# Will this change to a Trainium2 kernel pass its check?

The kernel runs 3 model parts in a row (fnetb, mingru, cerebras) on the 8 cores of one Trainium2 chip. It is written with Tile and Bass and kept as a source tree under src/, which a build step joins into one file. The check builds it, runs it in the instruction-level simulator with the race detector on, and compares the outputs with a reference. The source before the change passes.

## The change

~~~diff
--- a/src/cerebras/mix.py
+++ b/src/cerebras/mix.py
@@ -3,10 +3,10 @@
 from src.cerebras.spread import SLOTS, weight_left
 from src.common.env import ACT, ALU, P
 from src.common.turns import turn_blocks
-def weighted_sum(env, head, bank):
-    values, spread = env.get("values", "spread_p")
+def weighted_sum(env, head):
+    values, spread = env.get("values"), env.get("spread_p")[head]
     quads = SLOTS[head] // 4
-    ps = env.arena.bank("mix", bank, [P])
+    ps = env.arena.bank("mix", head, [P])
     for q in range(quads):
         for j in range(4):
             for group in range(4):
@@ -14,18 +14,16 @@
                 env.nc.tensor.matmul(ps[group * 32 : (group + 1) * 32, :], weight_left(spread, head, group, q, j),
                                      values[quad // QUADS][:, quad % QUADS, j, :], start=q == 0 and j == 0,
                                      stop=q == quads - 1 and j == 3)
-    return ps
+    env.live.setdefault("sums", {})[head] = ps
 def mix(env):
     nc, take = env.nc, env.arena.take
-    v, new, inverse = env.get("v", "new_weights", "inverse")
+    v, new, inverse, sums = env.get("v", "new_weights", "inverse", "sums")
     out, turned, every = take("cerebras.mix"), take("cerebras.mix_turned"), take("cerebras.all_mix")
     parity = env.consts.parity(nc.vector)
     with env.exchange.open(every[:]) as port:
         for head in range(2):
-            ps = weighted_sum(env, head, 2 + head)
-            nc.vector.scalar_tensor_tensor(v[:, head, :], v[:, head, :], new[head][:], ps[:], ALU.mult, ALU.add)
-            nc.scalar.activation(out[:, head, :], v[:, head, :], ACT.Copy, scale=inverse[head][:])
-        for head in range(2):
+            nc.vector.scalar_tensor_tensor(v[:, head, :], v[:, head, :], new[head][:], sums[head][:], ALU.mult, ALU.add)
+            nc.vector.tensor_scalar(out[:, head, :], v[:, head, :], inverse[head][:], None, ALU.mult)
             t = turn_blocks(env, 6 + head, [out[:, head, :]])
             if head == 0:
                 nc.vector.tensor_copy(turned[:, bass.ds(parity * 64, P)], t[:, 0, :])
--- a/src/cerebras/norms.py
+++ b/src/cerebras/norms.py
@@ -23,7 +23,7 @@
     x = env.get("all_x2")[:].rearrange("p r n -> p (r n)")
     normed, h = take("cerebras.normed_m"), take("cerebras.h_m")
     cols = [slice(i * 384, (i + 1) * 384) for i in range(4)]
-    moments, rstd = mean_and_rstd(env, [x[:, c] for c in cols], EPS)
+    moments, rstd = mean_and_rstd(env, [x[:, c] for c in cols], EPS, mark="x2")
     center(env, [normed[:, c] for c in cols], [x[:, c] for c in cols], moments, rstd)
     turn_out(env, normed[:], [h[:, m, :] for m in range(BLOCKS)], 0, "cerebras_g_m", "cerebras_b_m")
     env.put(cerebras_h_m=h)
--- a/src/cerebras/out_proj.py
+++ b/src/cerebras/out_proj.py
@@ -12,7 +12,7 @@
         accumulate(env, ps[:], [(heads[:, h * P : (h + 1) * P], w_o[:, h, :]) for h in range(HEADS)])
         add_rows(env, ps[:], env.consts.row("cerebras_b_o"))
         own = x[:, bass.ds((env.consts.number(nc.vector) % 4) * COLS, COLS)]
-        nc.vector.tensor_tensor(short[:], ps[:], own, ALU.add)
+        env.marks.set("mix", nc.vector.tensor_tensor(short[:], ps[:], own, ALU.add))
         port.all_gather(short[:])
         nc.vector.tensor_tensor(x2[:], ps[:], own, ALU.add)
         nc.gpsimd.tensor_tensor(x2[:], x2[:], env.get("bias_down")[:], ALU.add)
--- a/src/cerebras/plan.py
+++ b/src/cerebras/plan.py
@@ -13,7 +13,8 @@
     "w_up": ("wa", 18432, [4, CORE_HIDDEN], BF16, BLOCKS // 4),
     "w_down": ("wa", 0, [2, WIDTH], BF16, HIDDEN_BLOCKS // 2),
     "spread_q": ("wb", 0, [6144], BF16),
-    "spread_p": ("wb", 12288, [6144], BF16),
+    "spread_p0": ("wb", 12288, [4096], BF16),
+    "spread_p1": ("wb", 20480, [2048], BF16),
     "w_o": ("wb", 24576, [BLOCKS, COLS], BF16),
     "head_bias": ("const", 6144, [2, 2], F32),
     "head_rows": ("const", 6176, [2, 128], BF16),
@@ -24,7 +25,7 @@
     "v": ("act", 4096, [2, 128], F32),
     "scratch": ("act", 5120, [128], F32),
     "h": ("act", 6144, [2, BLOCKS, 128], BF16),
-    "weights": ("act", 12288, [2, 4, 4, 32], BF16),
+    "weights": ("act", 12288, [4, 4, 32], BF16, 2),
     "mix": ("act", 14336, [2, 128], BF16),
     "mix_turned": ("act", 14848, [COLS], BF16),
     "all_mix": ("act", 15360, [8, COLS], BF16),
--- a/src/cerebras/scores.py
+++ b/src/cerebras/scores.py
@@ -1,26 +1,23 @@
 from src.cerebras.spread import SLOTS, left, spread_query_view
 from src.common.env import ALU, P
 def clear_spread(env):
-    spread_q, spread_p = env.arena.take("cerebras.spread_q"), env.arena.take("cerebras.spread_p")
-    env.nc.vector.memset(spread_q[:], 0.0)
-    env.nc.vector.memset(spread_p[:], 0.0)
+    spread_q, spread_p = env.arena.take("cerebras.spread_q"), [env.arena.take(f"cerebras.spread_p{i}") for i in range(2)]
+    for tile in (spread_q, *spread_p):
+        env.nc.vector.memset(tile[:], 0.0)
     env.put(spread_q=spread_q, spread_p=spread_p)
 def spread_query(env):
     q, spread = env.get("q", "spread_q")
     for head in range(2):
         own = q[:, head, :].rearrange("p (g c) -> p g c", g=4)[:, :, : SLOTS[head]]
         env.nc.vector.tensor_copy(spread_query_view(spread, head), own)
-def scores(env):
+def scores(env, head):
     keys, spread = env.get("keys", "spread_q")
-    out = []
-    for head in range(2):
-        ps = env.arena.bank("scores", 2 + head, [P])
-        for slot in range(SLOTS[head]):
-            for group in range(4):
-                env.nc.tensor.matmul(ps[group * 32 : (group + 1) * 32, :], left(spread, head, group, slot),
-                                     keys[head][:, group * SLOTS[head] + slot, :], start=slot == 0, stop=slot == SLOTS[head] - 1)
-        out.append(ps)
-    env.put(scores=out)
+    ps = env.arena.bank("scores", 2 + head, [P])
+    for slot in range(SLOTS[head]):
+        for group in range(4):
+            env.nc.tensor.matmul(ps[group * 32 : (group + 1) * 32, :], left(spread, head, group, slot),
+                                 keys[head][:, group * SLOTS[head] + slot, :], start=slot == 0, stop=slot == SLOTS[head] - 1)
+    env.live.setdefault("scores", {})[head] = ps
 def new_scores(env):
     nc = env.nc
     q, k = env.get("q", "k")
@@ -29,7 +26,7 @@
     for head in range(2):
         ps = env.arena.bank("new", 6 + head, [P])
         nc.tensor.matmul(ps[:], q[:, head, :], k[:, head, :], start=True, stop=True)
-        score = env.arena.small("new_score", [1])
+        score = env.arena.small(f"new_score_{head}", [1])
         nc.vector.scalar_tensor_tensor(scratch[:], ps[:], 1.0, env.consts.ident32[:], ALU.mult, ALU.mult, accum_out=score[:])
         out.append(score)
     env.put(new_scores=out)
--- a/src/cerebras/softmax.py
+++ b/src/cerebras/softmax.py
@@ -1,32 +1,30 @@
 from src.cerebras.spread import SLOTS, spread_weight_view
 from src.common.env import ACT, ALU, BF16, P
-def softmax(env):
-    nc, small = env.nc, env.arena.small
-    scores, new = env.get("scores", "new_scores")
-    weights = env.arena.take("cerebras.weights")
-    new_weights, inverse = [], []
-    for head in range(2):
-        peak, fresh, total = small("peak", [1]), small("fresh", [1]), small("total", [1])
-        nc.vector.reduce_max(peak[:], scores[head][:], axis=env.axis_x)
-        nc.vector.tensor_scalar(peak[:], peak[:], new[head][:], -1.0, ALU.max, ALU.mult)
-        fourfold = scores[head][:].rearrange("p (i j) -> p j i", j=4).unsqueeze(2).broadcast_to([P, 4, 4, 32])
-        nc.scalar.activation(weights[:, head], fourfold, ACT.Exp, bias=peak[:], accum_out=total[:])
-        nc.scalar.activation(fresh[:], new[head][:], ACT.Exp, bias=peak[:])
-        nc.vector.scalar_tensor_tensor(total[:], total[:], 0.25, fresh[:], ALU.mult, ALU.add)
-        nc.vector.reciprocal(total[:], total[:])
-        new_weights.append(fresh)
-        inverse.append(total)
-    env.put(weights=weights, new_weights=new_weights, inverse=inverse)
-def spread_weights(env):
+def softmax(env, head):
     nc = env.nc
-    weights, spread = env.get("weights", "spread_p")
-    for head in range(2):
-        turned = env.arena.bank("weights", 4 + head, [4, P], BF16)
-        for j in range(4):
-            nc.tensor.transpose(turned[:, j, :], weights[:, head, j].rearrange("p d i -> p (d i)"), env.consts.ident[:])
-        n = SLOTS[head]
-        for s in range(4):
-            own = turned[s * 32 : (s + 1) * 32].rearrange("p j (g c) -> p g c j", g=4)[:, :, s:n:4, :]
-            out = spread_weight_view(spread, head, s)
-            nc.vector.tensor_copy(out, own) if s % 2 else nc.scalar.activation(out, own, ACT.Copy)
+    small = lambda name: env.arena.small(f"{name}_{head}", [1])
+    scores, new = env.get("scores")[head], env.get("new_scores")[head]
+    if head == 0:
+        env.put(weights=[env.arena.take("cerebras.weights", i) for i in range(2)], new_weights={}, inverse={})
+    weights = env.get("weights")[head]
+    peak, fresh, total = small("peak"), small("fresh"), small("total")
+    nc.vector.reduce_max(peak[:], scores[:], axis=env.axis_x)
+    nc.vector.tensor_scalar(peak[:], peak[:], new[:], -1.0, ALU.max, ALU.mult)
+    fourfold = scores[:].rearrange("p (i j) -> p j i", j=4).unsqueeze(2).broadcast_to([P, 4, 4, 32])
+    nc.scalar.activation(weights[:], fourfold, ACT.Exp, bias=peak[:], accum_out=total[:])
+    nc.scalar.activation(fresh[:], new[:], ACT.Exp, bias=peak[:])
+    nc.vector.scalar_tensor_tensor(total[:], total[:], 0.25, fresh[:], ALU.mult, ALU.add)
+    nc.vector.reciprocal(total[:], total[:])
+    env.get("new_weights")[head] = fresh
+    env.get("inverse")[head] = total
+def spread_weights(env, head):
+    nc = env.nc
+    weights, spread = env.get("weights")[head], env.get("spread_p")[head]
+    turned = env.arena.bank("weights", 4 + head, [4, P], BF16)
+    for j in range(4):
+        nc.tensor.transpose(turned[:, j, :], weights[:, j].rearrange("p d i -> p (d i)"), env.consts.ident[:])
+    for s in range(4):
+        own = turned[s * 32 : (s + 1) * 32].rearrange("p j (g c) -> p g c j", g=4)[:, :, s : SLOTS[head] : 4, :]
+        out = spread_weight_view(spread, head, s)
+        nc.scalar.activation(out, own, ACT.Copy) if head else nc.vector.tensor_copy(out, own)
 
--- a/src/cerebras/spread.py
+++ b/src/cerebras/spread.py
@@ -10,10 +10,10 @@
     return tile[:, at : at + 32]
 def spread_weight_view(tile, head, s):
     quads = SLOTS[head] // 4
-    first = tile[s * 32 : (s + 1) * 32, START[head] + s : START[head] + s + 1]
+    first = tile[s * 32 : (s + 1) * 32, s : s + 1]
     partitions = list(first.ap)[0]
     return bass.AP(first.tensor, first.offset, [list(partitions), [quads * 128, 4], [132, quads], [32, 4]])
 def weight_left(tile, head, group, quad, j):
-    at = START[head] + ((group * (SLOTS[head] // 4) + quad) * 4 + j) * 32
+    at = ((group * (SLOTS[head] // 4) + quad) * 4 + j) * 32
     return tile[:, at : at + 32]
 
--- a/src/common/consts.py
+++ b/src/common/consts.py
@@ -2,14 +2,15 @@
 from concourse import bass
 from concourse.masks import make_identity
 from src.common.env import BF16, CORES, F32, P
-from src.common.vectors import COLUMNS, EARLY_ROWS, ROWS, count, load_vectors
+from src.common.vectors import COLUMNS, EARLY_ROWS, FIRST_COLUMNS, ROWS, count, load_vectors
 BEFORE, NOT_BEFORE, ODD, EVEN = 0, 3, 6, 7
 PLAN = {
     "ident": ("const", 0, [P], BF16),
     "ident32": ("const", 256, [P], F32),
     "ones": ("const", 768, [P], BF16),
     "place_row": ("const", 1024, [9], F32),
-    "columns": ("const", 1088, [count(COLUMNS)], F32),
+    "columns_a": ("const", 1088, [count(COLUMNS[:FIRST_COLUMNS])], F32),
+    "columns_b": ("const", 1152, [count(COLUMNS[FIRST_COLUMNS:])], F32),
     "rows": ("const", 1536, [sum(n for _, n in ROWS)], BF16),
     "minus_half": ("const", 7520, [1], F32),
     "place_short": ("const", 7552, [9], BF16),
@@ -40,9 +41,9 @@
         self.load_place()
         self.vectors = load_vectors(env, nc.scalar)
     def column(self, name, block=0, n=1):
-        first, size = self.vectors.where[name]
+        columns, first, size = self.vectors.where[name]
         assert block + n <= size
-        return self.vectors.columns[:, first + block : first + block + n]
+        return columns[:, first + block : first + block + n]
     def row(self, name, first=0, n=None):
         rows, start, size = self.vectors.where[name]
         n = size - first if n is None else n
--- /dev/null
+++ b/src/common/tables.py
@@ -0,0 +1,4 @@
+def load_table(env, function):
+    spot = env.arena.small("table", [1])
+    env.nc.scalar.activation(spot[:], env.consts.ident32[:, 0:1], function)
+
--- a/src/common/turns.py
+++ b/src/common/turns.py
@@ -9,17 +9,15 @@
 def turn_out(env, row, outs, bank, gain, bias=None):
     nc, column = env.nc, env.consts.column
     blocks = len(outs)
-    half = (blocks + 1) // 2
-    for start in (0, half):
-        part = range(start, min(start + half, blocks))
-        turned = turn_blocks(env, bank + start // half, [row[:, every(blocks, m)] for m in part])
-        for m in part:
-            scale, shift = column(gain, m), column(bias, m) if bias else None
-            source = turned[:, m - start, :]
-            if m % 2:
-                nc.scalar.activation(outs[m], source, ACT.Identity, bias=shift if bias else 0.0, scale=scale)
-            elif bias:
-                nc.vector.tensor_scalar(outs[m], source, scale, shift, ALU.mult, ALU.add)
-            else:
-                nc.vector.tensor_scalar(outs[m], source, scale, None, ALU.mult)
+    turned = [env.arena.bank("turn", bank + i, [(blocks + 1) // 2, P], BF16) for i in range(2)]
+    for m, out in enumerate(outs):
+        source = turned[m % 2][:, m // 2, :]
+        nc.tensor.transpose(source, row[:, every(blocks, m)], env.consts.ident[:])
+        scale, shift = column(gain, m), column(bias, m) if bias else None
+        if m % 2:
+            nc.scalar.activation(out, source, ACT.Identity, bias=shift if bias else 0.0, scale=scale)
+        elif bias:
+            nc.vector.tensor_scalar(out, source, scale, shift, ALU.mult, ALU.add)
+        else:
+            nc.vector.tensor_scalar(out, source, scale, None, ALU.mult)
 
--- a/src/common/vectors.py
+++ b/src/common/vectors.py
@@ -1,5 +1,5 @@
 from types import SimpleNamespace
-from src.common.env import BF16, P
+from src.common.env import ACT, BF16, P
 from src.common.products import every
 COLUMNS = (
     ("fnetb_g_a0", 6), ("fnetb_b_a0", 6), ("fnetb_b_m0up", 12),
@@ -12,6 +12,7 @@
 )
 HEADS = ("cerebras_b_q", "cerebras_b_k")
 EARLY_ROWS = (("fnetb_g_b0", 768), ("fnetb_b_b0", 768))
+FIRST_COLUMNS = 2
 def count(columns):
     return sum(n for _, n in columns)
 def load_vectors(env, engine):
@@ -31,19 +32,20 @@
     with env.tc.tile_critical(done={(sem, 16 * len(loads)): [tile[:] for tile in (*tiles, heads)]}):
         for out, in_ in loads:
             engine.dma_start(out=out, in_=in_).then_inc(sem, 16)
-    return SimpleNamespace(where=where, heads=heads, columns=None)
-def spread_columns(env, bank):
+    return SimpleNamespace(where=where, heads=heads)
+def spread_columns(env, bank, first, last):
     nc, v = env.nc, env.consts.vectors
-    ps = env.arena.bank("columns", bank, [count(COLUMNS)])
+    total = count(COLUMNS[first:last])
+    ps = env.arena.bank("columns", bank, [total])
+    tile = env.arena.take("const.columns_a" if first == 0 else "const.columns_b")
     at = 0
-    for name, n in COLUMNS:
-        row, start, size = v.where[name]
-        v.where[name] = (at, n)
+    for name, n in COLUMNS[first:last]:
+        row, begin, size = v.where[name]
         for k in range(n):
-            nc.tensor.matmul(ps[:, at + k : at + k + 1], row[:, start:][:, every(n, k, 0, size)], env.consts.ones[:, :1], start=True, stop=True)
+            nc.tensor.matmul(ps[:, at + k : at + k + 1], row[:, begin:][:, every(n, k, 0, size)], env.consts.ones[:, :1], start=True, stop=True)
+        v.where[name] = (tile, at, n)
         at += n
-    v.columns = env.arena.take("const.columns")
-    nc.vector.tensor_copy(v.columns[:], ps[:])
+    nc.vector.tensor_copy(tile[:], ps[:])
 def turn_heads(env, bank):
     turned = env.arena.bank("heads", bank, [2, 3], dtype=BF16)
     env.nc.tensor.transpose(turned[:].rearrange("p v h -> p (v h)"), env.consts.vectors.heads[:], env.consts.ident[:6, :6])
@@ -55,5 +57,5 @@
     for first in range(0, n, step):
         ps = env.arena.bank("spread_row", bank, [step])
         nc.tensor.matmul(ps[:], env.consts.ones[:], env.consts.row(name, first, step), start=True, stop=True)
-        nc.vector.tensor_copy(out[:, first : first + step], ps[:])
+        nc.scalar.activation(out[:, first : first + step], ps[:], ACT.Copy)
 
--- a/src/fnetb/block.py
+++ b/src/fnetb/block.py
@@ -9,7 +9,9 @@
     for i, (f, slots) in enumerate(own_first(HIDDEN_BLOCKS, OWN_FIRST)):
         ps = env.arena.bank("up", i % 4, [slots.stop - slots.start, P])
         accumulate(env, ps[:], [(w_up[k][:, every(HIDDEN_BLOCKS, f)], x1[:, slots, k * P : (k + 1) * P]) for k in range(BLOCKS)])
-        nc.scalar.activation(hidden[:, f, slots, :], ps[:], ACT.Gelu_apprx_tanh, bias=c.column("fnetb_b_m0up", f))
+        done = nc.scalar.activation(hidden[:, f, slots, :], ps[:], ACT.Gelu_apprx_tanh, bias=c.column("fnetb_b_m0up", f))
+        if i == OWN_FIRST:
+            env.marks.set("x1", done)
     env.put(hidden=hidden)
 def down(env):
     x1, hidden, w_down = env.get("x1", "hidden", "fnetb_w_down")
--- a/src/mingru/block.py
+++ b/src/mingru/block.py
@@ -13,7 +13,9 @@
             accumulate(env, ps[-1][:], [(w[k][:, every(HIDDEN_BLOCKS, f)], h[:, slots, k * P : (k + 1) * P]) for k in range(BLOCKS)])
         out = hidden[:, f, slots, :]
         nc.scalar.activation(out, ps[0][:], ACT.Silu)
-        nc.vector.tensor_tensor(out, ps[1][:], out, ALU.mult)
+        gated = nc.vector.tensor_tensor(out, ps[1][:], out, ALU.mult)
+        if i == OWN_FIRST:
+            env.marks.set("h_m", gated)
     env.put(hidden=hidden)
 def down(env):
     x1, hidden, w_down = env.get("mingru_x1", "hidden", "mingru_w_down")
--- a/src/mingru/recurrence.py
+++ b/src/mingru/recurrence.py
@@ -27,7 +27,9 @@
             nc.scalar.activation(k, gate[:, 0, :], ACT.Tanh, bias=bias[:, c : c + 1], scale=0.5)
             nc.gpsimd.tensor_scalar(f, k, -0.5, 0.5, ALU.mult, ALU.add)
             nc.gpsimd.tensor_scalar(k, k, 0.5, 0.5, ALU.mult, ALU.add)
-            nc.vector.scalar_tensor_tensor(f, update[:, 0, :], consts.column("mingru_b_u", c), f, ALU.add, ALU.mult)
+            gated = nc.vector.scalar_tensor_tensor(f, update[:, 0, :], consts.column("mingru_b_u", c), f, ALU.add, ALU.mult)
+            if (slot, c) == (OTHER, 0):
+                env.marks.set("h", gated)
             if before:
                 scans(*before)
             before = (c, slot)
--- a/src/schedule.py
+++ b/src/schedule.py
@@ -3,13 +3,15 @@
 from src.cerebras import norms as cerebras_norms
 from src.cerebras.cache import load_keys, load_values, turn_keys
 from src.cerebras.hand_over import hand_over
-from src.cerebras.mix import mix
+from src.cerebras.mix import mix, weighted_sum
 from src.cerebras.out_proj import out_proj as cerebras_out
 from src.cerebras.qkv import key, query, value
 from src.cerebras.scores import clear_spread, new_scores, scores, spread_query
 from src.cerebras.softmax import softmax, spread_weights
+from src.common.env import ACT
 from src.common.outputs import store_columns, store_tokens
-from src.common.vectors import spread_columns
+from src.common.tables import load_table
+from src.common.vectors import COLUMNS, FIRST_COLUMNS, spread_columns
 from src.fnetb import block as fnetb_block
 from src.fnetb import loads as fnetb_loads
 from src.fnetb.norm_a import norm_a
@@ -29,74 +31,89 @@
     return lambda env: load_values(env, range(first, last))
 def hold(mark):
     return lambda env: env.stream.hold(mark)
+def table(function):
+    return lambda env: load_table(env, function)
 STAGES = (
     ("f.load", fnetb_loads.load_transform),
     ("short", lambda env: env.stream.shorten()),
     ("f.load", fnetb_loads.load_up),
+    ("f.turn", turn_time),
+    ("f.mix_time", mix_time),
+    ("f.columns", lambda env: spread_columns(env, 7, 0, FIRST_COLUMNS)),
+    ("f.mix_width", mix_width),
+    ("f.rows", fnetb_loads.spread_rows),
+    ("f.norm_a", norm_a),
+    ("f.columns", lambda env: spread_columns(env, 7, FIRST_COLUMNS, len(COLUMNS))),
+    ("table", table(ACT.Gelu_apprx_tanh)),
+    ("f.up", fnetb_block.up),
+    ("hold", hold("x1")),
     ("f.load", fnetb_loads.load_down),
     ("m.load", mingru_loads.load_gates),
-    ("f.turn", turn_time),
-    ("f.mix_time", mix_time),
-    ("f.mix_width", mix_width),
-    ("f.columns", lambda env: spread_columns(env, 7)),
-    ("c.load", keys_in(0, 4)),
-    ("m.load", mingru_loads.load_side_and_out),
-    ("c.load", keys_in(4, 7)),
-    ("f.norm_a", norm_a),
-    ("f.rows", fnetb_loads.spread_rows),
+    ("f.down", fnetb_block.down),
     ("c.bias", cerebras_loads.pick_biases),
     ("m.place", lambda env: env.consts.spread_place(7)),
-    ("f.up", fnetb_block.up),
-    ("f.down", fnetb_block.down),
-    ("c.keys", keys_turned(0, "aaaaaa")),
     ("f.norm_b", norm_b),
-    ("m.load", mingru_loads.load_gate_up),
-    ("m.load", mingru_loads.load_down),
+    ("hold", hold("f.sums")),
+    ("m.load", mingru_loads.load_side_and_out),
+    ("c.load", keys_in(0, 2)),
+    ("table", table(ACT.Silu)),
     ("m.norm_a", mingru_norms.norm_a),
     ("m.scans", local_scans),
+    ("hold", hold("h")),
+    ("c.load", keys_in(2, 7)),
+    ("m.load", mingru_loads.load_gate_up),
     ("m.share_ends", share_ends),
     ("m.side", side_branch),
     ("m.weigh", weigh_scans),
-    ("c.keys", keys_turned(6, "aaaa")),
+    ("c.keys", keys_turned(0, "aaaaaa")),
     ("m.start", start_states),
-    ("hold", hold("ends")),
-    ("c.load", keys_in(7, 8)),
-    ("c.load", cerebras_loads.load_q),
     ("m.finish", finish_scans),
     ("m.out", out_proj),
     ("hold", hold("m.sums")),
+    ("m.load", mingru_loads.load_down),
+    ("c.keys", keys_turned(6, "aaaaa")),
+    ("m.norm_m", mingru_norms.norm_m),
+    ("m.gate_up", mingru_block.gate_up),
+    ("hold", hold("h_m")),
+    ("c.load", keys_in(7, 10)),
+    ("c.load", cerebras_loads.load_q),
     ("c.load", cerebras_loads.load_kv),
-    ("c.keys", keys_turned(10, "aaaaa")),
-    ("m.norm_m", mingru_norms.norm_m),
-    ("c.load", keys_in(8, 12)),
-    ("c.load", values_in(0, 3)),
-    ("f.store", lambda env: store_tokens(env, 0, env.get("y0")[:])),
-    ("m.gate_up", mingru_block.gate_up),
     ("c.clear", clear_spread),
     ("m.down", mingru_block.down),
     ("c.clear", cerebras_norms.clear_slots),
     ("c.hand_over", hand_over),
-    ("c.keys", keys_turned(15, "adadadada")),
+    ("c.keys", keys_turned(11, "adadad")),
+    ("hold", hold("y1")),
+    ("c.load", keys_in(10, 12)),
+    ("c.keys", keys_turned(17, "adadada")),
     ("c.norm_a", cerebras_norms.norm_a),
     ("hold", hold("x")),
-    ("c.load", values_in(3, 9)),
+    ("c.load", values_in(0, 12)),
     ("c.load", cerebras_loads.load_out),
-    ("c.load", values_in(9, 12)),
-    ("c.load", cerebras_loads.load_up),
     ("c.bias", cerebras_loads.spread_bias_down),
     ("c.query", query),
     ("c.query", spread_query),
-    ("c.scores", scores),
     ("c.key", key),
     ("c.new", new_scores),
+    ("table", table(ACT.Exp)),
+    ("c.scores", lambda env: scores(env, 0)),
+    ("c.scores", lambda env: scores(env, 1)),
+    ("c.softmax", lambda env: softmax(env, 0)),
     ("c.value", value),
+    ("c.softmax", lambda env: softmax(env, 1)),
+    ("c.weights", lambda env: spread_weights(env, 0)),
+    ("c.weights", lambda env: spread_weights(env, 1)),
+    ("table", table(ACT.Gelu_apprx_tanh)),
+    ("c.mix", lambda env: weighted_sum(env, 0)),
+    ("c.mix", lambda env: weighted_sum(env, 1)),
+    ("c.mix", mix),
+    ("f.store", lambda env: store_tokens(env, 0, env.get("y0")[:])),
+    ("c.out", cerebras_out),
+    ("hold", hold("mix")),
+    ("c.load", cerebras_loads.load_up),
     ("c.load", cerebras_loads.load_down),
-    ("c.softmax", softmax),
-    ("c.weights", spread_weights),
-    ("c.mix", mix),
-    ("c.out", cerebras_out),
+    ("c.norm_m", cerebras_norms.norm_m),
     ("m.store", lambda env: store_tokens(env, 1, env.get("y1")[:])),
-    ("c.norm_m", cerebras_norms.norm_m),
     ("c.up", cerebras_block.up),
     ("c.down", cerebras_block.down),
     ("c.store", lambda env: store_columns(env, 2, env.get("y2")[:], env.arena.take("cerebras.box"))),
~~~

## Review

The diff moves f.rows ahead of norm_a, splits const.columns, drops the hold on ends, and adds other holds, marks and small tiles. Where in src/ are marks, holds, banks, small tiles and spread rows defined and used?

~~~text
$ grep -rnE 'marks|hold\(|def (bank|small|take|get|put|spread_rows|spread_row)|spread_row|mark=|arena\.bank|EARLY_ROWS' src
src/schedule.py:30:def hold(mark):
src/schedule.py:31:    return lambda env: env.stream.hold(mark)
src/schedule.py:46:    ("f.rows", fnetb_loads.spread_rows),
src/schedule.py:62:    ("hold", hold("ends")),
src/schedule.py:67:    ("hold", hold("m.sums")),
src/schedule.py:81:    ("hold", hold("x")),
src/common/halves.py:11:            ps = env.arena.bank("other", 2 + c)
src/common/halves.py:20:        ps = env.arena.bank("own", 4 + c)[:, :CHUNK]
src/common/arena.py:28:    def take(self, name, copy=0, parts=P):
src/common/arena.py:34:    def take_all(self, name):
src/common/arena.py:36:    def bank(self, name, bank, shape=(512,), dtype=F32, parts=P):
src/common/arena.py:40:    def small(self, tag, shape, dtype=F32, parts=P):
src/common/stream.py:13:    def hold(self, mark):
src/common/stream.py:14:        self.holder = self.env.marks[mark]
src/common/consts.py:5:from src.common.vectors import COLUMNS, EARLY_ROWS, ROWS, count, load_vectors
src/common/consts.py:19:    "early_rows": ("act", 12288, [sum(n for _, n in EARLY_ROWS)], BF16),
src/common/consts.py:68:        ps = arena.bank("place", bank, [9])
src/common/vectors.py:14:EARLY_ROWS = (("fnetb_g_b0", 768), ("fnetb_b_b0", 768))
src/common/vectors.py:20:    for tile, names in (("const.column_rows", [(name, n * P) for name, n in COLUMNS]), ("const.rows", ROWS), ("const.early_rows", EARLY_ROWS)):
src/common/vectors.py:37:    ps = env.arena.bank("columns", bank, [count(COLUMNS)])
src/common/vectors.py:48:    turned = env.arena.bank("heads", bank, [2, 3], dtype=BF16)
src/common/vectors.py:51:def spread_row(env, name, out, bank):
src/common/vectors.py:56:        ps = env.arena.bank("spread_row", bank, [step])
src/common/turns.py:5:    turned = env.arena.bank(name, bank, [len(blocks), rows], BF16)
src/common/env.py:14:        self.marks = Marks()
src/common/env.py:17:    def put(self, **tiles):
src/common/env.py:19:    def get(self, *names):
src/common/norms.py:9:def mean_and_rstd(env, chunks, eps, mark=None):
src/common/norms.py:15:            env.marks.set(mark, first)
src/fnetb/block.py:10:        ps = env.arena.bank("up", i % 4, [slots.stop - slots.start, P])
src/fnetb/loads.py:2:from src.common.vectors import spread_row
src/fnetb/loads.py:18:def spread_rows(env):
src/fnetb/loads.py:20:    spread_row(env, "fnetb_g_b0", gain, 6)
src/fnetb/loads.py:21:    spread_row(env, "fnetb_b_b0", bias, 7)
src/fnetb/norm_b.py:9:    env.marks.set("f.sums", add_halves(env, own, theirs, total))
src/fnetb/transform.py:15:    sums = [env.arena.bank("mix", 2 + j, [2, 256]) for j in range(3)]
src/fnetb/transform.py:27:    outs = [env.arena.bank("width", 5 + c) for c in range(2)]
src/mingru/chain.py:30:    env.marks.set("ends", nc.vector.tensor_tensor(a[:], product, before, ALU.mult))
src/mingru/block.py:12:            ps.append(env.arena.bank("gate_up", bank, [slots.stop - slots.start, P]))
src/mingru/block.py:25:    env.marks.set("y1", add_halves(env, own, x1, y))
(55 lines in all)
~~~

The list, cut short, places bank, take, small, hold and some of the markers: f.rows uses banks 6 and 7, width uses banks 5 and 6, early_rows sits at act 12288. Following the moved f.mix_width: which banks, tiles and engines does it use?

~~~text
$ cat -n src/fnetb/transform.py | sed -n '1,45p'
1	from src.common.env import ACT, P
2	from src.common.products import every
3	from src.common.turns import turn_blocks
4	from src.fnetb.config import BLOCKS, CHUNK, TIME_BLOCKS
5	def turn_time(env):
6	    nc, time = env.nc, env.get("time")
7	    turned = env.arena.take("fnetb.turned_time")
8	    for i in range(2):
9	        ps = turn_blocks(env, i, [time[:, i, every(TIME_BLOCKS, k)] for k in range(TIME_BLOCKS)])
10	        nc.vector.tensor_copy(turned[:, :, i * P : (i + 1) * P], ps[:])
11	    env.put(turned_time=turned)
12	def mix_time(env):
13	    nc = env.nc
14	    x, turned = env.get("x", "turned_time")
15	    sums = [env.arena.bank("mix", 2 + j, [2, 256]) for j in range(3)]
16	    for k in range(TIME_BLOCKS):
17	        for m in range(BLOCKS):
18	            nc.tensor.matmul(sums[m // 2][:, m % 2, :], x[k // 2][:, k % 2, every(BLOCKS, m)], turned[:, k, :],
19	                             start=k == 0 and m % 2 == 0, stop=k == TIME_BLOCKS - 1 and m % 2 == 1)
20	    mixed = env.arena.take("fnetb.mixed")
21	    for j in range(3):
22	        nc.vector.tensor_copy(mixed[:, 2 * j : 2 * j + 2, :P], sums[j][:, :, :P])
23	        nc.scalar.activation(mixed[:, 2 * j : 2 * j + 2, P:], sums[j][:, :, P:], ACT.Copy, scale=-1.0)
24	    env.put(mixed=mixed)
25	def mix_width(env):
26	    x_own, mixed, width = env.get("x_own", "mixed", "width")
27	    outs = [env.arena.bank("width", 5 + c) for c in range(2)]
28	    cols = [slice(c * CHUNK, (c + 1) * CHUNK) for c in range(2)]
29	    for m in range(BLOCKS):
30	        for i in range(2):
31	            for c in range(2):
32	                env.nc.tensor.matmul(outs[c][:, :CHUNK], mixed[:, m, i * P : (i + 1) * P], width[m // 2][:, i, m % 2, cols[c]],
33	                                     start=m == 0 and i == 0, stop=False)
34	    for c in range(2):
35	        env.nc.tensor.matmul(outs[c][:, :CHUNK], env.consts.ident[:], x_own[:, cols[c]], start=False, stop=True)
36	    env.put(mixed_x=[out[:, :CHUNK] for out in outs])
~~~

Lines 27 to 36 leave fnetb's mixed_x in banks 5 and 6, unread there, and f.rows, now before norm_a, claims bank 6 at loads.py line 20. When does norm_a read mixed_x, and what does it allocate?

~~~text
$ cat -n src/fnetb/norm_a.py | sed -n '1,40p'
1	from src.common.env import P
2	from src.common.halves import OTHER, OWN
3	from src.common.norms import center, mean_and_rstd
4	from src.common.turns import turn_out
5	from src.fnetb.config import BLOCKS, CHUNK, EPS
6	def norm_a(env):
7	    x, x1, normed = env.get("mixed_x"), env.arena.take("fnetb.x1"), env.arena.take("fnetb.normed")
8	    with env.exchange.open(x1[:, OTHER, :]) as port:
9	        moments, rstd = mean_and_rstd(env, x, EPS)
10	        center(env, [normed[:, c * CHUNK : (c + 1) * CHUNK] for c in range(2)], x, moments, rstd)
11	        outs = [x1[:, OWN, m * P : (m + 1) * P] for m in range(BLOCKS)]
12	        turn_out(env, normed[:], outs, 0, "fnetb_g_a0", "fnetb_b_a0")
13	        port.swap(x1[:, OWN, :])
14	    env.put(x1=x1)
~~~

The transform lines showed banks 5 and 6 held by mixed_x, but not what a second claim on a bank does; the first list gives bank, take and small in arena.py. How does it map a bank number to a slot, and who releases the slot?

~~~text
$ cat -n src/common/arena.py | sed -n '1,60p'
1	from math import prod
2	from concourse import bass
3	from src.common.env import BF16, F32, P
4	ZONES = {
5	    "const": (0, 8192),
6	    "key": (8192, 49152),
7	    "val": (57344, 49152),
8	    "wa": (106496, 36864),
9	    "wb": (143360, 36864),
10	    "act": (180224, 30720),
11	}
12	BANK_BYTES = 2048
13	BANKS = 8
14	SIZE = {BF16: 2, F32: 4}
15	class Arena:
16	    def __init__(self, tc, stack, plans):
17	        self.sbuf = stack.enter_context(tc.tile_pool(name="arena", bufs=1))
18	        self.psum = stack.enter_context(tc.tile_pool(name="banks", bufs=1, space=bass.MemoryType.PSUM))
19	        self.small_pool = stack.enter_context(tc.tile_pool(name="small", bufs=2))
20	        self.plan = {f"{layer}.{name}": spec for layer, plan in plans.items() for name, spec in plan.items()}
21	        for name, (zone, at, shape, dtype, *copies) in self.plan.items():
22	            need = prod(shape) * SIZE[dtype] * (copies[0] if copies else 1)
23	            assert at % 32 == 0 and at + need <= ZONES[zone][1], f"{name} does not fit in zone {zone}: {at} + {need}"
24	        self.serial = 0
25	    def label(self, name):
26	        self.serial += 1
27	        return f"{name.replace('.', '_')}_{self.serial}"
28	    def take(self, name, copy=0, parts=P):
29	        zone, at, shape, dtype, *copies = self.plan[name]
30	        assert copy < (copies[0] if copies else 1)
31	        offset = ZONES[zone][0] + at + copy * prod(shape) * SIZE[dtype]
32	        label = self.label(name)
33	        return self.sbuf.tile([parts, *shape], dtype, name=label, tag=label, offset=offset)
34	    def take_all(self, name):
35	        return [self.take(name, i) for i in range(self.plan[name][4])]
36	    def bank(self, name, bank, shape=(512,), dtype=F32, parts=P):
37	        assert prod(shape) * SIZE[dtype] <= (BANKS - bank) * BANK_BYTES
38	        label = self.label(f"ps_{name}")
39	        return self.psum.tile([parts, *shape], dtype, name=label, tag=label, offset=bank * BANK_BYTES)
40	    def small(self, tag, shape, dtype=F32, parts=P):
41	        return self.small_pool.tile([parts, *shape], dtype, name=tag, tag=tag)
~~~

Arena line 39 gives each PSUM tile its own tag at offset bank times 2048, so width's tile 6 and spread_row's tile 6 share bytes while norm_a reads later. Every tag being new, how does the pool in lib treat tiles that overlap by offset?

~~~text
$ grep -rnE 'overlap|released|offset=|wait.*release|use.after|stale' lib/concourse
(library or docs, not printed)
~~~

Those lib lines did not show the overlap rule. Arena line 39 gives explicit offsets; what do the docs say of releases and overlapping placement?

~~~text
$ grep -rnE 'offset=|releas|overlapping|deadlock' docs
(library or docs, not printed)
~~~

The docs pointed to programming-models/02-tile.md lines 48 to 65: overlapping offsets are allowed and the first write waits for tiles written earlier there. Reading those lines: what happens when an earlier tile, like width's bank 6, is used after a later tile's first write?

~~~text
$ cat -n docs/trainium-docs/programming-models/02-tile.md | sed -n '46,66p'
(library or docs, not printed)
~~~

Line 48 answers: a tile's first write waits for the last use of tiles written earlier on its bytes, so spread_row's bank 6 waits for norm_a's reads of mixed_x. From norm_a lines 9 and 10: which engines make those reads in mean_and_rstd and center?

~~~text
$ cat -n src/common/norms.py | sed -n '1,45p'
1	from src.common.env import ACT, ALU, P
2	from src.common.turns import turn_out
3	def inverse_root(env, square, eps):
4	    nc = env.nc
5	    rstd = env.arena.small("rstd", [1])
6	    nc.vector.tensor_scalar(rstd[:], square, eps, None, ALU.add)
7	    nc.gpsimd.tensor_tensor(rstd[:], rstd[:], env.consts.minus_half[:], ALU.pow)
8	    return rstd
9	def mean_and_rstd(env, chunks, eps, mark=None):
10	    nc, arena = env.nc, env.arena
11	    stats = arena.small("stats", [len(chunks), 6])
12	    for i, chunk in enumerate(chunks):
13	        first = nc.vector.bn_stats(stats[:, i, :], chunk)
14	        if mark and i == 0:
15	            env.marks.set(mark, first)
16	    moments = arena.small("moments", [2])
17	    nc.vector.bn_aggr(moments[:], stats[:])
18	    return moments, inverse_root(env, moments[:, 1:2], eps)
19	def center(env, outs, chunks, moments, rstd):
20	    nc = env.nc
21	    shift = env.arena.small("shift", [1])
22	    nc.vector.scalar_tensor_tensor(shift[:], moments[:, 0:1], -1.0, rstd[:], ALU.mult, ALU.mult)
23	    for i, (out, chunk) in enumerate(zip(outs, chunks)):
24	        if i % 2:
25	            nc.scalar.activation(out, chunk, ACT.Identity, bias=shift[:], scale=rstd[:])
26	        else:
27	            nc.vector.tensor_scalar(out, chunk, moments[:, 0:1], rstd[:], ALU.subtract, ALU.mult)
28	def rms_columns(env, row, normed, out, gain, bank, eps):
29	    nc = env.nc
30	    width = row.shape[1]
31	    total = env.arena.small("squares", [1])
32	    nc.scalar.activation(normed, row, ACT.Square, scale=float(width) ** -0.5, accum_out=total[:])
33	    rstd = inverse_root(env, total[:], eps)
34	    nc.vector.tensor_scalar(normed, row, rstd[:], None, ALU.mult)
35	    turn_out(env, normed, out, bank, gain)
~~~

Norms line 25 answers: ScalarE reads chunk 1, bank 6, while lines 13 and 27 are VectorE. The diff makes spread_row's copy ScalarE too, ahead in program order. Does src fix program order per engine, or let the scheduler reorder; how does Marks.set work?

~~~text
$ grep -rnE 'TileContext|manual_schedule|priority|reorder|STAGES|class Marks|def set|add_manual_dep|declare_|holder|tile_scheduler|in_order|"(mixed|x1|normed|gain_b|bias_b|early_rows|column_rows|gain|bias|rows_b|width|x_own|w_up|w_down|time|turned_time)"|small_rows' src
src/schedule.py:32:STAGES = (
src/schedule.py:105:    with env.tc.manual_schedule():
src/schedule.py:106:        for name, stage in STAGES:
src/common/stream.py:10:        self.holder = None
src/common/stream.py:14:        self.holder = self.env.marks[mark]
src/common/stream.py:22:        if self.holder is not None:
src/common/stream.py:23:            wait_for(self.env, section, self.holder, "the stream is held")
src/common/stream.py:24:            self.holder = None
src/common/consts.py:17:    "column_rows": ("wb", 0, [P * count(COLUMNS)], BF16),
src/common/consts.py:19:    "early_rows": ("act", 12288, [sum(n for _, n in EARLY_ROWS)], BF16),
src/common/ordering.py:4:    env.tc.add_manual_dep(later, earlier.name, SYNC, reason=why)
src/common/ordering.py:5:class Marks:
src/common/ordering.py:8:    def set(self, name, instruction):
src/fnetb/plan.py:5:    "width": ("key", 12288, [2, 2, WIDTH], BF16, 3),
src/fnetb/plan.py:6:    "time": ("key", 30720, [2, TOKENS], BF16),
src/fnetb/plan.py:7:    "turned_time": ("key", 34816, [TIME_BLOCKS, 256], BF16),
src/fnetb/plan.py:8:    "x_own": ("key", 38912, [WIDTH], BF16),
src/fnetb/plan.py:9:    "mixed": ("key", 40448, [BLOCKS, 256], BF16),
src/fnetb/plan.py:10:    "w_up": ("val", 0, [2, HALF_HIDDEN], BF16, BLOCKS // 2),
src/fnetb/plan.py:11:    "w_down": ("val", 18432, [4, WIDTH], BF16, HIDDEN_BLOCKS // 4),
src/fnetb/plan.py:12:    "normed": ("act", 0, [WIDTH], BF16),
src/fnetb/plan.py:13:    "x1": ("act", 3072, [2, WIDTH], BF16),
src/fnetb/plan.py:18:    "gain": ("act", 24576, [WIDTH], BF16),
src/fnetb/plan.py:19:    "bias": ("act", 26112, [WIDTH], BF16),
src/fnetb/block.py:7:    x1, w_up = env.get("x1", "fnetb_w_up")
src/fnetb/block.py:15:    x1, hidden, w_down = env.get("x1", "hidden", "fnetb_w_down")
src/fnetb/transform.py:6:    nc, time = env.nc, env.get("time")
src/fnetb/transform.py:14:    x, turned = env.get("x", "turned_time")
src/fnetb/transform.py:26:    x_own, mixed, width = env.get("x_own", "mixed", "width")
src/fnetb/transform.py:27:    outs = [env.arena.bank("width", 5 + c) for c in range(2)]
src/mingru/plan.py:10:    "w_up": ("wb", 12288, [3, HALF_HIDDEN], BF16, BLOCKS // 3),
src/mingru/plan.py:11:    "w_down": ("wb", 24576, [4, WIDTH], BF16, HIDDEN_BLOCKS // 4),
src/mingru/plan.py:22:    "normed": ("act", 0, [WIDTH], BF16),
src/mingru/loads.py:9:    load_named(env, ("w_gate", "w_mgate"), ("w_up", "w_mup"))
src/mingru/loads.py:11:    load_named(env, ("w_down", "w_mdown"))
src/cerebras/plan.py:13:    "w_up": ("wa", 18432, [4, CORE_HIDDEN], BF16, BLOCKS // 4),
src/cerebras/plan.py:14:    "w_down": ("wa", 0, [2, WIDTH], BF16, HIDDEN_BLOCKS // 2),
src/cerebras/plan.py:21:    "normed": ("act", 21504, [WIDTH], BF16),
~~~

Schedule line 105 runs the stages under tc.manual_schedule, but what that fixes and Marks.set's body were not shown. loads.py line 20 from the first list calls spread_row; how many claims on bank 6 does it make, in what engine order, and what does each copy wait for?

~~~text
$ cat -n src/common/vectors.py | sed -n '14,60p'
14	EARLY_ROWS = (("fnetb_g_b0", 768), ("fnetb_b_b0", 768))
15	def count(columns):
16	    return sum(n for _, n in columns)
17	def load_vectors(env, engine):
18	    ins, take = env.ins, env.arena.take
19	    where, loads, tiles = {}, [], []
20	    for tile, names in (("const.column_rows", [(name, n * P) for name, n in COLUMNS]), ("const.rows", ROWS), ("const.early_rows", EARLY_ROWS)):
21	        tile = take(tile, parts=1)
22	        tiles.append(tile)
23	        at = 0
24	        for name, n in names:
25	            loads.append((tile[:, at : at + n], ins[name].rearrange("(o n) -> o n", o=1)))
26	            where[name] = (tile, at, n)
27	            at += n
28	    heads = take("const.heads", parts=6)
29	    loads += [(heads[3 * i : 3 * i + 3, :], ins[name].rearrange("(h e) -> h e", e=P)) for i, name in enumerate(HEADS)]
30	    sem = env.tc.alloc_semaphore("vectors")
31	    with env.tc.tile_critical(done={(sem, 16 * len(loads)): [tile[:] for tile in (*tiles, heads)]}):
32	        for out, in_ in loads:
33	            engine.dma_start(out=out, in_=in_).then_inc(sem, 16)
34	    return SimpleNamespace(where=where, heads=heads, columns=None)
35	def spread_columns(env, bank):
36	    nc, v = env.nc, env.consts.vectors
37	    ps = env.arena.bank("columns", bank, [count(COLUMNS)])
38	    at = 0
39	    for name, n in COLUMNS:
40	        row, start, size = v.where[name]
41	        v.where[name] = (at, n)
42	        for k in range(n):
43	            nc.tensor.matmul(ps[:, at + k : at + k + 1], row[:, start:][:, every(n, k, 0, size)], env.consts.ones[:, :1], start=True, stop=True)
44	        at += n
45	    v.columns = env.arena.take("const.columns")
46	    nc.vector.tensor_copy(v.columns[:], ps[:])
47	def turn_heads(env, bank):
48	    turned = env.arena.bank("heads", bank, [2, 3], dtype=BF16)
49	    env.nc.tensor.transpose(turned[:].rearrange("p v h -> p (v h)"), env.consts.vectors.heads[:], env.consts.ident[:6, :6])
50	    return turned
51	def spread_row(env, name, out, bank):
52	    nc = env.nc
53	    n = out.shape[1]
54	    step = 384 if n % 384 == 0 else n
55	    for first in range(0, n, step):
56	        ps = env.arena.bank("spread_row", bank, [step])
57	        nc.tensor.matmul(ps[:], env.consts.ones[:], env.consts.row(name, first, step), start=True, stop=True)
58	        nc.vector.tensor_copy(out[:, first : first + step], ps[:])
~~~

Lines 53 to 58 answer: 768 columns in steps of 384 give two bank-6 tiles, each a TensorE matmul then a copy, ScalarE after the diff, waiting for that matmul. From schedule line 105: does manual_schedule keep each engine's emission order?

~~~text
$ grep -rnE manual_schedule docs/trainium-docs/programming-models/02-tile.md
(library or docs, not printed)
~~~

The docs answer in 02-tile.md line 184: with no engines listed, every engine issues in written order while Tile adds waits. Schedule line 105 lists none; do lines 98 to 115 run every stage in that region, in the STAGES order, with nothing that reorders?

~~~text
$ cat -n src/schedule.py | sed -n '98,115p'
98	    ("m.store", lambda env: store_tokens(env, 1, env.get("y1")[:])),
99	    ("c.norm_m", cerebras_norms.norm_m),
100	    ("c.up", cerebras_block.up),
101	    ("c.down", cerebras_block.down),
102	    ("c.store", lambda env: store_columns(env, 2, env.get("y2")[:], env.arena.take("cerebras.box"))),
103	)
104	def run(env):
105	    with env.tc.manual_schedule():
106	        for name, stage in STAGES:
107	            with env.nc.named_scope(name):
108	                stage(env)
~~~

Lines 104 to 108 answer: stages run in STAGES order inside one manual_schedule without engines, and nothing there reorders. The bank 6 hazard is therefore worked through and fires as a cycle; the other hazards remain open. Will the check on the changed kernel report that cycle of waits?

## Verdict

1. The diff moves f.rows from after norm_a to before it and turns spread_row's copy from VectorE to ScalarE.
2. transform.py lines 27 and 36 leave mixed_x in banks 5 and 6. norm_a line 7 takes it; norms.py line 13 reads both chunks on VectorE, and line 25 reads chunk 1, bank 6, on ScalarE.
3. loads.py line 20 gives spread_row bank 6. Arena line 39 puts its tile on the bytes of mixed_x's second tile. By 02-tile.md line 48 its first write, the TensorE matmul, waits for that tile's last use, now ahead in norm_a. Before the change, norm_a had been written first, so its reads preceded that matmul.
4. Schedule lines 104 to 108 run STAGES in order under manual_schedule without engines; by line 184 of that page each engine keeps written order.
5. ScalarE issues spread_row's copy first, which waits for the matmul; the matmul waits for ScalarE's center on bank 6, which stands behind that copy. The cycle closes on ScalarE, so neither can go on. Tile adds the wait, so a bad read of bank 6 is excluded.
6. Open, not worked through: the dropped hold on ends with the reordered loads, per-head small tags, column_rows in wb until the second spread_columns, and Marks.set. The proven cycle outweighs them. Outcome: deadlock, likely refused by the build.

Forecast: deadlock.

## The check

~~~text
tile_stack_fnetb_mingru_cerebras.py: 43 modules, 1379 lines
E   concourse.bass_interp.DeadlockException: Deadlock detected!
E   Tile ps_spread_row_35_348 (needed by I-349, InstMatmult from src/common/vectors.py:59) is waiting for a slot of tag 'ps_spread_row_35' (without tag= or offset=, a tile's tag is its name) of pool 'banks' (bufs=1); live tiles on the bytes of that tag's free slots: ps_width_32_318.
E   If tiles on the same bytes must be live at the same time, give one of them other bytes, for example with offset= or a larger ring window.
Core 0 deadlocked waiting for tile slot ps_spread_row_35_348 (space=PSUM, bytes=262144, tag=Some("ps_spread_row_35_banks_98")) in I-349
(cores stuck: [0]; every core's waits and its program are in check.log)
1 failed
~~~

## Finding the cause

The check reports a build deadlock: ps_spread_row_35 at vectors.py line 59 waits on live ps_width_32, as traced. From loads.py lines 18 to 21 of the first list: which banks does spread_rows pass, and where do its results go?

~~~text
$ cat -n src/fnetb/loads.py | sed -n '1,30p'
1	from src.common.env import P
2	from src.common.vectors import spread_row
3	def load_transform(env):
4	    take, ins, stream = env.arena.take, env.ins, env.stream
5	    time, x, width = take("fnetb.time"), env.arena.take_all("fnetb.x"), env.arena.take_all("fnetb.width")
6	    stream.load(time, [(time[:, i, :], ins[name][:, :]) for i, name in enumerate(("fnetb_cos_t", "fnetb_sin_t"))])
7	    rows = ins["fnetb_x"].rearrange("(p k) d -> p k d", p=P)
8	    for i, tile in enumerate(x):
9	        stream.load(tile, [(tile[:], rows[:, 2 * i : 2 * i + 2, :])])
10	    rows = [ins[name].rearrange("(p k) d -> p k d", p=P) for name in ("fnetb_cos_d", "fnetb_sin_d")]
11	    for i, tile in enumerate(width):
12	        stream.load(tile, [(tile[:, j], rows[j][:, 2 * i : 2 * i + 2, :]) for j in range(2)])
13	    env.put(time=time, x=x, width=width, x_own=env.consts.x_own)
14	def load_up(env):
15	    env.put(fnetb_w_up=env.stream.rows("fnetb.w_up", "fnetb_w_m0up"))
16	def load_down(env):
17	    env.put(fnetb_w_down=env.stream.rows("fnetb.w_down", "fnetb_w_m0down"))
18	def spread_rows(env):
19	    gain, bias = env.arena.take("fnetb.gain"), env.arena.take("fnetb.bias")
20	    spread_row(env, "fnetb_g_b0", gain, 6)
21	    spread_row(env, "fnetb_b_b0", bias, 7)
22	    env.put(fnetb_gain=gain, fnetb_bias=bias)
~~~

Lines 18 to 22 answer: gain goes through bank 6 and bias through bank 7, into fnetb.gain and fnetb.bias, whose placement was seen at plan.py lines 18 and 19. Does any other fnetb tile share their bytes or those of early_rows?

~~~text
$ cat -n src/fnetb/plan.py | sed -n '1,30p'
1	from src.common.env import BF16, F32
2	from src.fnetb.config import BLOCKS, HALF_HIDDEN, HIDDEN_BLOCKS, TIME_BLOCKS, TOKENS, WIDTH
3	PLAN = {
4	    "x": ("key", 0, [2, WIDTH], BF16, 4),
5	    "width": ("key", 12288, [2, 2, WIDTH], BF16, 3),
6	    "time": ("key", 30720, [2, TOKENS], BF16),
7	    "turned_time": ("key", 34816, [TIME_BLOCKS, 256], BF16),
8	    "x_own": ("key", 38912, [WIDTH], BF16),
9	    "mixed": ("key", 40448, [BLOCKS, 256], BF16),
10	    "w_up": ("val", 0, [2, HALF_HIDDEN], BF16, BLOCKS // 2),
11	    "w_down": ("val", 18432, [4, WIDTH], BF16, HIDDEN_BLOCKS // 4),
12	    "normed": ("act", 0, [WIDTH], BF16),
13	    "x1": ("act", 3072, [2, WIDTH], BF16),
14	    "hidden": ("act", 6144, [HIDDEN_BLOCKS, 2, 128], BF16),
15	    "mine": ("act", 12288, [WIDTH], BF16),
16	    "theirs": ("act", 15360, [WIDTH], BF16),
17	    "sum": ("act", 18432, [WIDTH], F32),
18	    "gain": ("act", 24576, [WIDTH], BF16),
19	    "bias": ("act", 26112, [WIDTH], BF16),
20	    "y": ("act", 27648, [WIDTH], BF16),
21	}
~~~

The plan lines answer: gain at 24576 and bias at 26112 share bytes with none of the other tiles listed there; early_rows at 12288 shares with mine, which is likely written later. Does moving the gain row from bank 6 to bank 4 let the kernel pass?

The message names ps_spread_row_35, first written by the TensorE matmul at vectors.py line 59, waiting for live tile ps_width_32. transform.py line 27 places the width tiles in banks 5 and 6, and norm_a reads them; norms.py line 25 reads chunk 1, bank 6, on ScalarE. The diff writes f.rows between mix_width and norm_a, and loads.py line 20 sends the gain row to bank 6. Under manual_schedule ScalarE issues spread_row's copy before that read, so the copy waits for the matmul, the matmul for the read, and the read stands behind the copy. The moved f.rows stage set it off, with the copy now on ScalarE. Bank 4 last held sums[2], whose copies at transform.py lines 22 and 23 are written earlier.

~~~diff
--- a/src/fnetb/loads.py
+++ b/src/fnetb/loads.py
@@ -17,7 +17,7 @@
     env.put(fnetb_w_down=env.stream.rows("fnetb.w_down", "fnetb_w_m0down"))
 def spread_rows(env):
     gain, bias = env.arena.take("fnetb.gain"), env.arena.take("fnetb.bias")
-    spread_row(env, "fnetb_g_b0", gain, 6)
+    spread_row(env, "fnetb_g_b0", gain, 4)
     spread_row(env, "fnetb_b_b0", bias, 7)
     env.put(fnetb_gain=gain, fnetb_bias=bias)
 
~~~

The build should get past ps_spread_row_35, because bank 4 is free after mix_time's copies, and bias in bank 7 waits for the copy of columns_a written before it. The kernel will likely pass; the reordered loads and holds were not worked through.

~~~text
tile_stack_fnetb_mingru_cerebras.py: 43 modules, 1379 lines
Relative error of output 0 in the simulator: 3.581e-03
Relative error of output 1 in the simulator: 6.006e-03
Relative error of output 2 in the simulator: 7.166e-03
1 passed
~~~

## Why

The change puts f.rows between mix_width and norm_a. In transform.py, mix_width leaves mixed_x in banks 5 and 6, and loads.py line 20 sent the fnetb gain row to bank 6. Under manual_schedule without engines, each engine issues in written order (02-tile.md line 184), so ScalarE has spread_row's copy ahead of center's read of bank 6 (src/common/norms.py line 25). The copy waits for the matmul, the matmul for that read, and the read stands behind the copy. The build stopped with ps_spread_row_35 waiting on live ps_width_32; moving only the gain row to bank 4 passed. The runs do not separate the stage's move from the copy's switch to ScalarE.

In these versions, f.rows written before norm_a deadlocked with the gain row in bank 6 and passed with it in bank 4; written after norm_a, bank 6 passed.

Read before the verdict: src/fnetb/transform.py:1-45, src/fnetb/norm_a.py:1-40, src/common/arena.py:1-60, docs/trainium-docs/programming-models/02-tile.md:46-66, src/common/norms.py:1-45, src/common/vectors.py:14-60, src/schedule.py:98-115.
